# Will this change to a Trainium2 kernel pass its check?

The kernel runs 3 model parts in a row (falcon, hunyuan, whisper) on the 8 cores of one Trainium2 chip. It is written with Tile and Bass and kept as a source tree under src/, which a build step joins into one file. The check builds it, runs it in the instruction-level simulator with the race detector on, and compares the outputs with a reference. The source before the change passes.

## The change

~~~diff
--- a/src/common/layout.py
+++ b/src/common/layout.py
@@ -41,9 +41,9 @@
 EARLY = [(E1, R2 - 1568), (E2, E3)]
 HUNYUAN_KEPT = [(E3, SHARED[0])]
 HUNYUAN_BANKS = dict(
-    condT=(5,), modps=(6, 7, 3), b01ps=(5,), bqkvps=(6,), turnh=(4,), turnv=(0,),
+    condT=(5,), modps=(6, 3), b01ps=(5,), bqkvps=(6,), turnh=(4,),
     tp=(4, 5, 6, 7),
-    se=(0, 1, 2, 0, 1, 5), s=(0, 1), st=(2, 4), row=(7,), pv=(6,),
+    e=(0, 2),
     xot=(1, 2), mxt=(3,), acc=(0, 1, 2),
     cacc=(0, 1), cs=(3, 4, 7, 3, 0, 1, 4, 7), css=(2,), ctp=(5,), cpv=(6,), m2t=(2,), coacc=(0, 1, 7),
     mean=(3,), var=(4,), gps=(6, 7, 6), bps=(5,), xps=(6, 7),
--- a/src/falcon/plan.py
+++ b/src/falcon/plan.py
@@ -54,9 +54,9 @@
     loaded = k.load("guest", *plan_first(), [k.up_read[3][3]], prio=70)
     k.here, k.stored, k.down_base, k.down_pe, k.copied, k.added = {}, {}, {}, {}, {}, {}
     for s in range(NS):
-        ready = plan_down(k, s)
+        k.finished = plan_down(k, s)
         if s < NS - 1:
-            plan_gather(k, s, ready)
+            plan_gather(k, s, k.finished)
             plan_store(k, s)
     plan_ahead(k, loaded)
     k.plan.run()
--- a/src/hunyuan/ahead.py
+++ b/src/hunyuan/ahead.py
@@ -1,10 +1,11 @@
-from src.common.base import BF, F32
+from src.common.base import BF, F32, block
+from src.common.exchange import Block
 from src.common.planner import SEM_US, Later
-from src.hunyuan.attention import alloc_attention, keys_of, max_of, scores_of
-from src.hunyuan.config import D, E, KT, NT, SL
+from src.hunyuan.attention import alloc_attention, plan_attention
+from src.hunyuan.config import D, E, HALF, KT, M_TXT, NT, SL
 from src.common.weights import rows_along, rows_apart
 from src.hunyuan.cross import (
-    alloc_text, plan_text, text_bias, text_gain, text_gained, text_kv, text_turn, text_turned,
+    alloc_text, plan_text, text_bias, text_gain, text_gained, text_kv, text_share, text_turn, text_turned,
 )
 from src.hunyuan.mod import matvec_steps, mod_finish, plan_wmod, silu_steps
 from src.hunyuan.oproj import load_own_rows, square
@@ -12,12 +13,14 @@
     alloc_heads, alloc_norm, alloc_stats, ln_apply, qk_out, qk_turn, qkv_bias, qkv_matmul, rms_apply, rms_scale,
     stats_steps, turn_steps,
 )
-from src.hunyuan.vectors import bias_steps, early_vector_steps, head_vector_steps, plan_late_vectors
+from src.hunyuan.vectors import (
+    bias_steps, early_vector_steps, head_vector_steps, late_vector_steps, plan_late_vectors,
+)
 def receive(k):
     k.start()
     k.m01 = k.keep("mall22", [128, 8, 22])
     return [k.m01]
-def plan_ahead(k, f, loaded):
+def plan_ahead(k, f, loaded, gather_last):
     op, send = f.plan.op, f.plan.send
     f.plan.add_banks("tp", len(k.memory.banks["tp"]))
     alloc_stats(k)
@@ -56,8 +59,36 @@
             turned[t0 // 2].append(done)
     heads_out = plan_qkv(k, f, op, turned, bias)
     settled = f.settle("settle_parts", "all", f.copied[3, 3], 9.0, 8.5)
-    text = plan_text_kv(k, op, plan_loads(k, f, turned[NT // 2 - 1], settled), settled)
-    plan_maxima(k, op, heads_out, text)
+    loads = plan_loads(k, f, turned[NT // 2 - 1], settled)
+    gained = plan_text_kv(k, op, loads["text"], settled)
+    opened = op("h_open", {"pool": (0.9, lambda: open_first(k, f.outbuf[3]))}, [f.finished, f.here[2], sent, settled], 4, scope="h_open")
+    shared = send("h_share", lambda: text_share(k), [opened, gained], 4, 8.0)
+    send("gather3", gather_last, [shared], 6, 8.0)
+    plan_second(k, op, send, loads, opened)
+    plan_attention(k, op, send, f.plan.add_banks, heads_out, opened)
+def open_first(k, outbuf):
+    k.Kall = k.keep("Kall", [128, 8, 2, M_TXT], BF, "early")
+    k.Vall = k.keep("Vall", [128, 8, 2, 2, E + 1], BF, "early")
+    k.mixg = [k.keep(f"mixg{hf}", [HALF, 8, SL], BF, "early") for hf in range(2)]
+    k.m2, k.m345 = (k.keep(f"mall{n}", [128, 8, n]) for n in (11, 33))
+    k.exchange.open(Block([k.m2, k.Kall, k.Vall, *k.mixg, outbuf], 7))
+def plan_second(k, op, send, loads, opened):
+    def pair(name, steps, deps):
+        (pe, us, emit), (dve, us_out, out) = steps
+        a = op(name, {pe: (us, emit)}, deps, 63, opens="tp", scope=name)
+        return op(name + ".out", {dve: (us_out, out)}, [a], 8, closes=[a], scope=name)
+    cell = {}
+    def emit(n):
+        if not cell:
+            k.cols = [block(j) for j in range(33)]
+            cell["part"] = k.keep("part2", [128, KT])
+            cell["steps"] = matvec_steps(k, k.wm2, k.cols[0:KT], cell["part"][:], "tp")
+        return cell["steps"][n][2]()
+    steps = [("pe", 0.062 * KT, lambda: emit(0)), ("dve", 0.1, lambda: emit(1))]
+    done = pair("h_mod2", steps, [loads["w_mod2"]])
+    gather = lambda: k.exchange.broadcast(k.m2[:], cell["part"][:], "sent", repeat="R p t -> S p R t")
+    send("send_mod2", gather, [done, opened], 5, 5.0)
+    pair("h_late", late_vector_steps(k, "tp"), [loads["text"]])
 def plan_text_kv(k, op, loaded, settled):
     at = lambda name, engine, us, emit, deps, prio, **kw: op(
         f"h_text.{name}", {engine: (us, emit)}, deps, prio, scope="h_text", **kw)
@@ -77,8 +108,7 @@
         normed.append(at(f"norm{i}", "dve", 0.3, lambda i=i, cell=cell: rms_apply(k, k.kz[i][:], cell["ss"], k.kn[i][:]), [c], 5))
     tq = Later(lambda: k.bank("tp", [128, 2, 2, 128], BF, name="tkn"))
     a = at("gain", "pe", 0.3, lambda: text_gain(k, tq.open()), normed, 59, opens="tp")
-    at("gained", "act", 0.75, lambda: text_gained(k, tq), [a], 5, closes=[a])
-    return a
+    return at("gained", "act", 0.75, lambda: text_gained(k, tq), [a], 5, closes=[a])
 def plan_loads(k, f, turned, settled):
     def w_o():
         k.wo = square(k, "w_o", lambda src: rows_along(src, KT))
@@ -98,7 +128,7 @@
         ("w_cq", 4.0, w_cq, [*turned, f.down_pe[3, 0]]),
     ):
         last = ops[name] = f.load("h_" + name, size, emit, [last, *free], prio=61)
-    return ops["text"]
+    return ops
 def plan_qkv(k, f, op, turned, bias):
     def alloc():
         alloc_norm(k)
@@ -112,8 +142,8 @@
             f"h_{tag}.{what}", {engine: (us, emit)}, deps, prio, scope="h_" + tag, **kw)
         qk, vv = Later(lambda: f.acc("acc", (128, 2, SL), name="qk")), Later(lambda w=where: f.acc(w, (128, SL), name="vv"))
         tq, cell = Later(lambda: k.bank("tp", [128, 4, 128], BF, name="tq")), {}
-        def matmul(tt=tt, qk=qk, vv=vv):
-            qkv_matmul(k, tt, qk.open(), vv.open())
+        def matmul(kts, tt=tt, qk=qk, vv=vv):
+            qkv_matmul(k, tt, qk.opened(), vv.opened(), kts)
         def bias_out(tt=tt, qk=qk, vv=vv, cell=cell):
             cell["z"] = k.z.next()
             qkv_bias(k, tt, qk.tile, vv.tile, cell["z"])
@@ -122,20 +152,16 @@
         def apply(cell=cell):
             cell["zn"] = k.zn.next()
             rms_apply(k, cell["z"][:], cell["ss"], cell["zn"][:, :, 0:E])
-        a = at("mm", "pe", 2.95, matmul, [*turned[tt // 2], ready], 60 + tt, opens=("acc", where))
-        b = at("bias", "dve", 0.85, bias_out, [a, bias], 4, closes=[(a, "acc"), (a, where)])
+        deps, first, a = [*turned[tt // 2], ready], None, None
+        for lo in range(0, KT, 4):
+            kts = range(lo, min(lo + 4, KT))
+            a = at(f"mm{lo}", "pe", 0.27 * len(kts), lambda kts=kts, matmul=matmul: matmul(kts), [*deps, a], 60 + tt,
+                   opens=None if first else ("acc", where))
+            first = first or a
+        b = at("bias", "dve", 0.85, bias_out, [a, bias], 4, closes=[(first, "acc"), (first, where)])
         c = at("rms", "act", 1.65, scale, [b], 4)
         d = at("norm", "dve", 0.5, apply, [c], 3)
         e = at("turn", "pe", 0.3, lambda tq=tq, cell=cell: qk_turn(k, cell["zn"], tq.open()), [d], 52, opens="tp")
         out[tt] = at("out", "act", 0.8, lambda tt=tt, tq=tq: qk_out(k, tt, tq), [e], 3, closes=[e])
     return out
-def plan_maxima(k, op, out, text):
-    keys = keys_of(0)
-    for n in range(4):
-        for i in range(3 if n < 2 else 2):
-            u, s, tag = n, Later(lambda: k.bank("tp", [128, 512], F32, name="se")), f"max{n}{i}"
-            scores = lambda u=u, i=i, s=s: scores_of(k, k.units[u], i, keys, s.open())
-            b = op(f"h_{tag}", {"pe": (0.27, scores)}, [text, *(out[t] for t in (3 * (n // 2) + i, 2))], 58, opens="tp", scope="h_" + tag)
-            most = lambda u=u, i=i, s=s: max_of(k, k.units[u], i, 0, keys, s)
-            op(f"h_{tag}.dve", {"dve": (0.48, most)}, [b], 6 + n // 2, closes=[b], scope="h_" + tag)
 
--- a/src/hunyuan/attention.py
+++ b/src/hunyuan/attention.py
@@ -1,13 +1,10 @@
 from src.common.base import ALU, BF, F32, block
 from src.common.evacuate import ACT, copy
-from src.common.ordering import scoped
-from src.common.planner import in_order
+from src.common.planner import Later, act_us, mm_us
 from src.common.softmax import divide_by_sums, exp_shifted, row_max
 from src.common.tensor import chain, to_row
 from src.hunyuan.config import E, NT, SL, T
 def alloc_attention(k):
-    k.sps = k.ring("s", [128, 512], F32)
-    k.stps = k.ring("st", [128, 2, 512], F32)
     k.pt = k.ring("pt", [128, NT, 384], BF, 3)
     k.mix = k.ring("mix", [128, 3, SL], BF, 2)
     k.neg = k.ring("neg", [128, 3, 2], F32, 4)
@@ -16,60 +13,74 @@
     k.units = [{"id": (hf, h), "neg": k.neg.next()} for hf in range(2) for h in range(2)]
     for hf in range(2):
         k.units[2 * hf]["mix"] = k.units[2 * hf + 1]["mix"] = k.mix.next()
+def keys_of(part):
+    return range(T // 2, T) if part else range(0, T // 2)
 def scores_of(k, u, i, keys, s):
     (hf, h), n = u["id"], keys.stop - keys.start
     chain(k.nc, s[:, 0:n], [(k.qT[:, h, block(3 * hf + i)], k.kT[:, h, keys.start:keys.stop])])
 def max_of(k, u, i, part, keys, s):
     row_max(k.nc, u["neg"][:, i, part:part + 1], s[:, 0:keys.stop - keys.start], negate=True)
-def score_max(k, u, i, part, keys, s=None):
-    s = s or k.sps.next()
-    scores_of(k, u, i, keys, s)
-    max_of(k, u, i, part, keys, s)
-def max_row(k, u):
-    nc, (hf, h) = k.nc, u["id"]
-    row = k.bank("row", [128, 384], F32)
-    neg = k.negb.next()
-    nc.vector.tensor_tensor(neg[:], u["neg"][:, :, 0], u["neg"][:, :, 1], ALU.min)
+def least(k, u):
+    u["least"] = k.negb.next()
+    k.nc.vector.tensor_tensor(u["least"][:], u["neg"][:, :, 0], u["neg"][:, :, 1], ALU.min)
+def turn_least(k, u, row):
     for i in range(3):
-        to_row(nc, row[96:97, block(i)], neg[:, i:i + 1], k.ident)
-    copy(nc, ACT, k.qT[96:97, h, block(3 * hf, 3)], row[96:97, :])
-def exp_scores(k, u, pair):
-    nc, (hf, h) = k.nc, u["id"]
+        to_row(k.nc, row[96:97, block(i)], u["least"][:, i:i + 1], k.ident)
+def put_least(k, u, row):
+    hf, h = u["id"]
+    copy(k.nc, ACT, k.qT[96:97, h, block(3 * hf, 3)], row[96:97, :])
+def scores_turned(k, u, pair, st):
+    hf, h = u["id"]
+    for j in range(2):
+        chain(k.nc, st[:, j, 0:384], [(k.kT[:, h, block(2 * pair + j)], k.qT[:, h, block(3 * hf, 3)])])
+def exp_of(k, u, pair, st):
     if pair == 0:
         u["pt"] = k.pt.next()
-    st = k.stps.next()
-    for j in range(2):
-        chain(nc, st[:, j, 0:384], [(k.kT[:, h, block(2 * pair + j)], k.qT[:, h, block(3 * hf, 3)])])
-    exp_shifted(nc, u["pt"][:, 2 * pair:2 * pair + 2, :], st[:, :, 0:384])
-def weigh_values(k, u, i):
-    nc, (_, h) = k.nc, u["id"]
-    if i == 0:
-        u["pv"] = k.bank("pv", [128, 3, E + 1], F32)
-    chain(nc, u["pv"][:, i, :], [(u["pt"][:, t, block(i)], k.V[:, t, h, :]) for t in range(NT)])
-    if i == 2:
-        divide_by_sums(nc, u["mix"][:, :, E * h:E * h + E], u["pv"], k.rec.next()[:])
-def keys_of(part):
-    return range(T // 2, T) if part else range(0, T // 2)
-@scoped
-def self_attention(k, second, last):
-    def E_(n, pair):
-        exp_scores(k, k.units[n], pair)
-    def V(n, i):
-        weigh_values(k, k.units[n], i)
-    def M(n, part, i):
-        score_max(k, k.units[n], i, part, keys_of(part))
-    def R(n):
-        max_row(k, k.units[n])
-    def X(hf):
-        k.exchange.broadcast(k.mixg[hf][:], k.units[2 * hf]["mix"][:], "sent", alone=hf == 1,
-                             rearrange="R (S j) t f -> S (t j) R f", sizes={"j": 16, "t": 3})
-    for n in range(2):
+    exp_shifted(k.nc, u["pt"][:, 2 * pair:2 * pair + 2, :], st[:, :, 0:384])
+def weigh_values(k, u, i, pv):
+    _, h = u["id"]
+    chain(k.nc, pv[:, i, :], [(u["pt"][:, t, block(i)], k.V[:, t, h, :]) for t in range(NT)])
+def divide(k, u, pv):
+    _, h = u["id"]
+    divide_by_sums(k.nc, u["mix"][:, :, E * h:E * h + E], pv, k.rec.next()[:])
+def plan_attention(k, op, send, add_banks, out, opened):
+    add_banks("m", 2)
+    add_banks("e", len(k.memory.banks["e"]))
+    unit = lambda n: k.units[n]
+    def maximum(n, part, i):
+        s, keys, name = Later(lambda: k.bank("tp", [128, 512], F32, name="se")), keys_of(part), f"h_max{n}{part}{i}"
+        pe = lambda: scores_of(k, unit(n), i, keys, s.open())
+        ready = [out[3 * (n // 2) + i], out[5 if part else 2]]
+        a = op(name, {"pe": (mm_us(384), pe)}, ready, 56 + n, opens=("tp", "m"), scope=name)
+        most = lambda: max_of(k, unit(n), i, part, keys, s)
+        return op(name + ".dve", {"dve": (0.5, most)}, [a], 6 + n, closes=[(a, "tp"), (a, "m")], scope=name)
+    def shift(n, maxima):
+        row, tag = Later(lambda: k.bank("tp", [128, 384], F32, name="row")), f"h_least{n}"
+        a = op(tag, {"dve": (0.16, lambda: least(k, unit(n)))}, maxima, 2, scope=tag)
+        b = op(tag + ".pe", {"pe": (mm_us(128, 3), lambda: turn_least(k, unit(n), row.open()))}, [a], 40, opens="tp", scope=tag)
+        return op(tag + ".put", {"act": (0.47, lambda: put_least(k, unit(n), row))}, [b], 2, closes=[b], scope=tag)
+    def exponential(n, pair, ready):
+        st, tag = Later(lambda: k.bank("e", [128, 2, 512], F32, name="st")), f"h_exp{n}{pair}"
+        a = op(tag, {"pe": (mm_us(384, 2), lambda: scores_turned(k, unit(n), pair, st.open()))}, ready, 45 + n, opens="e", scope=tag)
+        return op(tag + ".act", {"act": (act_us(768), lambda: exp_of(k, unit(n), pair, st))}, [a], 5, closes=[a], scope=tag)
+    def values(n, exps):
+        pv, tag, last = Later(lambda: k.bank("tp", [128, 3, E + 1], F32, name="pv")), f"h_pv{n}", None
+        first = None
         for i in range(3):
-            score_max(k, k.units[n], i, 1, keys_of(1), k.bank("se", [128, 512], F32))
-        if n == 0:
-            second()
-            R(0)
-    jobs = dict(E=E_, R=R, M=M, V=V, X=X, L=last)
-    in_order("E00 R1 M202 E01 M210 E02 M211 E10 M212 V00 R2 M302 E11 V01 M310 E12 M311 V02", jobs)
-    in_order("M312 E20 V10 R3 E21 V11 E22 V12 X0 E30 V20 E31 V21 E32 L V22 V30 V31 V32 X1", jobs)
+            pe = lambda i=i: weigh_values(k, unit(n), i, pv.opened())
+            last = op(f"{tag}.{i}", {"pe": (0.28, pe)}, [*exps, last], 45.5 + n, opens=None if first else "tp", scope=tag)
+            first = first or last
+        return op(tag + ".div", {"dve": (0.65, lambda: divide(k, unit(n), pv))}, [last], 3, closes=[first], scope=tag)
+    divided, mixed = {}, []
+    for n in range(4):
+        parts = [maximum(n, part, i) for part in range(2) for i in range(3)]
+        ready = [shift(n, parts)] + ([divided[n - 3]] if n == 3 else [])
+        divided[n] = values(n, [exponential(n, pair, ready) for pair in range(3)])
+        if n % 2:
+            hf = n // 2
+            gather = lambda hf=hf: k.exchange.broadcast(
+                k.mixg[hf][:], unit(2 * hf)["mix"][:], "sent", alone=hf == 1,
+                rearrange="R (S j) t f -> S (t j) R f", sizes={"j": 16, "t": 3})
+            mixed.append(send(f"h_mix{hf}", gather, [divided[n - 1], divided[n], opened], 5, 5.0))
+    return mixed
 
--- a/src/hunyuan/mod.py
+++ b/src/hunyuan/mod.py
@@ -36,10 +36,10 @@
         late.append(Load(wb, [(wb[:], src[128:176, cols])]))
         out.append((wa, wb))
     return out, plan + late
-def matvec_steps(k, pieces, cols, part):
+def matvec_steps(k, pieces, cols, part, bank="modps"):
     nc, n, ps = k.nc, len(cols), []
     def multiply():
-        ps.append(k.bank("modps", [128, len(pieces) * n, 2], F32))
+        ps.append(k.bank(bank, [128, len(pieces) * n, 2], F32, name="modps"))
         for half, rows in ((0, 128), (1, 48)):
             accumulate(nc, [(ps[0][:, i * n + j, :], w[half][:, c], k.sil[0:rows, half, :], i + j + half == 0, half == 1)
                                for i, w in enumerate(pieces) for j, c in enumerate(cols)])
--- a/src/hunyuan/plan.py
+++ b/src/hunyuan/plan.py
@@ -1,20 +1,19 @@
-from src.common.base import ACTF, ALU, BF, F32, block
+from src.common.base import ACTF, ALU, BF, F32
 from src.common.evacuate import spread
 from src.common.exchange import Block
 from src.common.handover import Rows
 from src.common.weights import Weight, rows_apart
-from src.hunyuan.attention import self_attention
-from src.hunyuan.config import D, E, H, HALF, HID, HT, KT, M_TXT, NT, OWN, SL
+from src.hunyuan.config import D, E, H, HALF, HID, HT, KT, NT, OWN, SL
 from src.hunyuan.context import warm_pe
 from src.hunyuan.cross import (
-    alloc_cross, co_part, cq_group, cq_norm, cross_scores, cross_turn, cross_values, text_share, turn_mix2,
+    alloc_cross, co_part, cq_group, cq_norm, cross_scores, cross_turn, cross_values, turn_mix2,
 )
 from src.hunyuan.ffn import alloc_ffn, prepare_up, up_first, up_second
 from src.hunyuan.mod import mod_finish, mod_matvec, plan_wmod
 from src.hunyuan.norm2 import centre, deviation, gate_rows, own_gate, residual_rows, split_gate
 from src.hunyuan.oproj import o_group, residual_base, square, turn_mix
 from src.hunyuan.qkv import plan_wqkv
-from src.hunyuan.vectors import plan_early_vectors, turn_vectors
+from src.hunyuan.vectors import plan_early_vectors
 def plan_first(k):
     k.wm01, plan_m01 = plan_wmod(k, "wmod01", 0, 22 * 128, pieces=2)
     vectors = plan_early_vectors(k)
@@ -23,20 +22,6 @@
 def take_rows(k, outbuf, stored):
     k.x = [outbuf[t // 2].view(D, 4 * (t % 2), 4) for t in range(NT)]
     k.x_stored = stored
-def open_first(k, outbuf):
-    k.Kall = k.keep("Kall", [128, 8, 2, M_TXT], BF, "early")
-    k.Vall = k.keep("Vall", [128, 8, 2, 2, E + 1], BF, "early")
-    k.mixg = [k.keep(f"mixg{hf}", [HALF, 8, SL], BF, "early") for hf in range(2)]
-    k.m2, k.m345 = (k.keep(f"mall{n}", [128, 8, n]) for n in (11, 33))
-    k.exchange.open(Block([k.m2, k.Kall, k.Vall, *k.mixg, outbuf], 7))
-    text_share(k)
-def to_self_attention(k):
-    k.cols = [block(j) for j in range(33)]
-    part2 = k.keep("part2", [128, 11])
-    def second():
-        mod_matvec(k, k.wm2, k.cols[0:KT], part2[:])
-        k.exchange.broadcast(k.m2[:], part2[:], "sent", repeat="R p t -> S p R t")
-    self_attention(k, second, lambda: turn_vectors(k))
 def load_w_co(k, store):
     k.stream.after_arrival("w_co", [], k.mixg[1][:])
     store()
--- a/src/hunyuan/qkv.py
+++ b/src/hunyuan/qkv.py
@@ -41,8 +41,8 @@
     names = enumerate(("w_q", "w_k", "w_v"))
     k.wqkv = [Weight(k, "wqkv", rows_along(k.ins[name], KT), KT, SL, plus=3872 * i) for i, name in names]
     return [w.load(0) for w in k.wqkv]
-def qkv_matmul(k, tt, qk, vv):
-    for kt in range(KT):
+def qkv_matmul(k, tt, qk, vv, kts):
+    for kt in kts:
         lhs = k.hT[:, kt, block(tt)]
         accumulate(k.nc, [(qk[:, i, :], lhs, k.wqkv[i].row(kt), i == 0 and kt == 0, kt == KT - 1) for i in range(2)])
         k.nc.tensor.matmul(vv[:], lhs, k.wqkv[2].row(kt), start=kt == 0, stop=kt == KT - 1)
--- a/src/hunyuan/vectors.py
+++ b/src/hunyuan/vectors.py
@@ -1,5 +1,4 @@
 from src.common.base import ALU, BF, F32
-from src.common.ordering import scoped
 from src.common.stream import Load, rows_of
 from src.common.tensor import spread_row, to_column, turn
 from src.common.vectors import Stack, on_all_partitions, side_by_side
@@ -62,12 +61,14 @@
             gq, gk = (k.headT[:, j:j + 1] for j in (2 * i, 2 * i + 1))
             nc.vector.scalar_tensor_tensor(k.gk[0:E, i:i + 1], gq, SCALE, gk, ALU.mult, ALU.mult)
     return [("pe", 0.2, turn_rows), ("dve", 0.4, out)]
-@scoped
-def turn_vectors(k):
-    nc = k.nc
-    ps = k.bank("turnv", [128, 96], BF)
-    k.late.turn(k, ps)
-    k.vecT = k.keep("vecT", [128, 83])
-    nc.vector.tensor_copy(k.vecT[:], ps[:, 0:83])
-    nc.vector.tensor_scalar(k.vecT[:, 22:33], k.vecT[:, 22:33], 1.0, None, ALU.add)
+def late_vector_steps(k, bank):
+    nc, ps = k.nc, []
+    def turn_rows():
+        ps.append(k.bank(bank, [128, 96], BF, name="turnv"))
+        k.late.turn(k, ps[0])
+    def out():
+        k.vecT = k.keep("vecT", [128, 83])
+        nc.vector.tensor_copy(k.vecT[:], ps[0][:, 0:83])
+        nc.vector.tensor_scalar(k.vecT[:, 22:33], k.vecT[:, 22:33], 1.0, None, ALU.add)
+    return [("pe", 0.1, turn_rows), ("dve", 0.45, out)]
 
--- a/src/schedule.py
+++ b/src/schedule.py
@@ -15,11 +15,8 @@
     falcon.up_to_gelu(f)
     def ahead(*args):
         hunyuan.take_rows(h, f.outbuf, f.out)
-        return plan_ahead(h, *args)
+        return plan_ahead(h, *args, lambda: gather_last(f))
     falcon.down_and_out(f, lambda: receive(h), lambda: hunyuan.plan_first(h), ahead)
-    hunyuan.open_first(h, f.outbuf[3])
-    gather_last(f)
-    hunyuan.to_self_attention(h)
     hunyuan.load_w_co(h, lambda: falcon.store_last(f))
     hunyuan.to_x1(h)
     hunyuan.to_x2(h, lambda: load_ahead(w))
~~~

## Review

The diff moves exchange.open, gather3 and the rest of self-attention (part of its score maxima was already planned) from after k.plan.run() into the planned section of src/falcon/plan.py, and it adds k.finished. Starting from that hunk: in what order do plan_down, plan_gather, plan_store and plan_ahead come before k.plan.run(), and which tiles are set up there?

~~~text
$ cat -n src/falcon/plan.py | sed -n '1,80p'
1	from src.common.base import BF, ENG, P
2	from src.common.exchange import Block
3	from src.common.layout import KB
4	from src.common.norms import RowStats
5	from src.common.topology import arms
6	from src.falcon.attention import plan_attention, plan_exchange_mix
7	from src.falcon.config import DC, KD, NB, NS
8	from src.falcon.constants import plan_constants, plan_zero_scores
9	from src.falcon.down import make_outbuf, plan_down, plan_gather, plan_load_w_down, plan_store, store_ops
10	from src.falcon.ln1 import plan_ln1_qkv
11	from src.falcon.oproj import plan_ln2, plan_loads_o, plan_o_proj
12	from src.falcon.up import plan_load_w_up, plan_up
13	def up_to_gelu(k):
14	    k.w_up, k.ready_up, k.w_down, k.ready_down = {}, {}, {}, {}
15	    k.hid, k.hid_ready, k.up_read = {}, {}, {}
16	    k.h_mid = k.at("h", [P, 8, KD // 4 * P], BF, "h_mid", plus=8 * KB)
17	    k.h_in = k.at("h_in", [P, 8, KD // 2 * P], BF)
18	    k.mix_in = [k.at("mix_in", [P, 8, 2, P], BF, f"mix_in{s}", plus=s * 4 * KB) for s in range(NS)]
19	    k.h2 = [k.at("h2", [P, 4, 4, P], BF, f"h2_{s}", plus=s * 4 * KB) for s in range(NS)]
20	    k.st2 = [k.keep(f"st2_{s}", [P, 4, 6]) for s in range(NS)]
21	    k.stats2 = [RowStats(k.st2[s][:], k.keep(f"ln2_sums{s}", [P, 3])) for s in range(NS)]
22	    k.exchange.open(Block([k.h_mid, k.h_in, *k.mix_in, *k.h2, *k.st2], 21))
23	    plan_constants(k)
24	    plan_zero_scores(k)
25	    plan_ln1_qkv(k)
26	    plan_loads_o(k)
27	    k.junk = [(k.at("junk", [P, 512], BF, f"junk{n}", plus=n * KB), None) for n in range(2)]
28	    mix_src = [k.at("mix_src", [P, 2, 2, P], BF, f"mix_src{s}", plus=s * KB) for s in range(NS)]
29	    mixed = [plan_attention(k, j, mix_src[j // 2]) for j in range(NB)]
30	    sent = [plan_exchange_mix(k, s, mix_src[s], mixed[2 * s : 2 * s + 2]) for s in range(NS)]
31	    stats = [plan_o_proj(k, s, sent[s]) for s in range(NS)]
32	    k.h2_in = [plan_ln2(k, s, stats[s]) for s in range(NS)]
33	    qkv = lambda b: [k.k_done[b], k.q_done[b], k.v_done[b], k.v_done[b + 1]]
34	    plan_load_w_up(k, 0, k.x_read, 1.3, pace=k.k_done[4])
35	    plan_load_w_up(k, 2, [*k.x2_ready, k.x_done[1]], 1.4, pace=k.k_done[4])
36	    plan_load_w_up(k, 3, qkv(0) + qkv(2), 1.5, pace=k.k_done[4])
37	    plan_load_w_up(k, 1, qkv(4) + qkv(6), 1.6)
38	    for s in range(NS):
39	        after = [k.last_exp]
40	        if s:
41	            after.append(k.settle(f"settle_h2_{s - 1}", f"h2_{s - 1}", k.h2_in[s - 1], 8.0, 8.5))
42	        plan_up(k, s, [k.h2_in[s], k.o_done[2]], after)
43	    plan_load_w_down(k, 2, mixed, 1.7, pace=k.hid_ready[1][1])
44	    plan_load_w_down(k, 1, qkv(6), 1.8, pace=k.hid_ready[2][1])
45	    plan_load_w_down(k, 3, k.up_read[3][0:1], 1.9)
46	    plan_load_w_down(k, 0, k.up_read[3][1:2], 2.0)
47	    k.plan.run()
48	def down_and_out(k, receive, plan_first, plan_ahead):
49	    k.exchange.close()
50	    make_outbuf(k)
51	    k.recv = [k.at("recv", [P, 3, DC], BF, f"recv{s}", plus=s * 3 * KB) for s in range(NS)]
52	    tiles = receive()
53	    k.exchange.open(Block([*k.recv, *k.outbuf[: NS - 1], *tiles], 3 * NS + NS + len(tiles)))
54	    loaded = k.load("guest", *plan_first(), [k.up_read[3][3]], prio=70)
55	    k.here, k.stored, k.down_base, k.down_pe, k.copied, k.added = {}, {}, {}, {}, {}, {}
56	    for s in range(NS):
57	        ready = plan_down(k, s)
58	        if s < NS - 1:
59	            plan_gather(k, s, ready)
60	            plan_store(k, s)
61	    plan_ahead(k, loaded)
62	    k.plan.run()
63	def store_last(k):
64	    with k.nc.named_scope("store3"):
65	        for _, rank in arms(k.tc, ENG.SP):
66	            if rank == 0:
67	                for store in store_ops(k, NS - 1):
68	                    store()
~~~

The lines show that the old order ran plan_ahead and then k.plan.run() at line 62, after an exchange.open at line 53, and that the last value of ready belonged to the last s. Following plan_down, plan_gather and store_ops from line 9: what does plan_down return, and what do here, the gathers and outbuf[3] wait for in src/falcon/down.py?

~~~text
$ cat -n src/falcon/down.py | sed -n '1,80p'
1	from concourse import bass
2	from src.common.base import ALU, BF, F32, P
3	from src.common.evacuate import ACT
4	from src.common.exchange import Move
5	from src.common.handover import Rows
6	from src.common.layout import KB
7	from src.common.planner import Later, act_us, dve_us, mm_us
8	from src.common.topology import ALL_ENGINES, FAR_ENGINES, NEAR_ENGINES, xor_index
9	from src.common.weights import Weight, rows_apart
10	from src.falcon.config import DC, KF, NS
11	def plan_load_w_down(k, i, deps, prio, pace=None):
12	    def cols_of_peer(t, n):
13	        cols = bass.ds(xor_index(k.core.on(k.nc.sync) % 4, i) * DC, DC)
14	        return rows_apart(k.ins["w_down"][t * P : (t + n) * P, cols])
15	    key = ("w_up1", "w_down1", "w_down2", "w_up0")[i]
16	    k.w_down[i] = w = Weight(k, key, cols_of_peer, KF, DC, 4, whole=True, name=f"w_down{i}")
17	    plain = lambda part: lambda: k.stream.plain(w.load(part))
18	    k.ready_down[i] = [k.load(f"w_down{i}.{part}", 0.5, plain(part), deps, prio=prio, pace=pace) for part in range(4)]
19	def _matmuls(k, s, i, acc, f0=0, count=KF):
20	    hid = lambda f: k.hid[s][:, f, :]
21	    return k.w_down[i].moving(k.nc, acc.opened()[:], hid, ts=range(f0, f0 + count))
22	def _plan_own(k, s, bank, rest, waits):
23	    nc, tag = k.nc, f"down{s}"
24	    acc = Later(lambda: k.acc(bank, (P, DC), name="down"))
25	    def step(f0):
26	        pe = lambda: _matmuls(k, s, 0, acc, f0, 4)
27	        return f"{tag}.0.{f0}", mm_us(DC, 4), pe, [k.hid_ready[s][f0 // 4], k.ready_down[0][f0 // 4]]
28	    first, k.down_pe[s, 0] = k.plan.accumulate(bank, [step(f0) for f0 in range(0, KF, 4)], 50 + s, scope=tag)
29	    op, done, last = k.ops(tag), k.own[s], k.down_pe[s, 0]
30	    if s < NS - 1:
31	        final = lambda: nc.vector.tensor_tensor(done[:], acc[:], rest[:], ALU.add)
32	        return op(f"{tag}.final", {"dve": (0.1 + dve_us(DC), final)}, [last, *waits], 5, closes=[first])
33	    add = lambda: nc.vector.tensor_tensor(rest[:], acc[:], rest[:], ALU.add)
34	    added = op(f"{tag}.own", {"dve": (0.1 + dve_us(DC), add)}, [last, k.down_base[s]], 5, closes=[first])
35	    final = lambda: nc.vector.tensor_copy(done[:], rest[:])
36	    return op(f"{tag}.final", {"dve": (dve_us(DC), final)}, [added, *waits], 60)
37	def _plan_for_peer(k, s, i, bank, rest, waits):
38	    nc, tag = k.nc, f"down{s}"
39	    op, name = k.ops(tag), f"{tag}.{i}"
40	    acc = Later(lambda: k.acc(bank, (P, DC), name="down"))
41	    part = k.at("part", [P, DC], BF, f"part{s}_{i}", plus=(3 * s + i - 1) * DC * 2)
42	    def section():
43	        in_ = acc.open()[:]
44	        reads = [k.hid[s][:], k.w_down[i].chunks[0][0][:]]
45	        k.drain.run(f"down{s}_{i}", reads, [(lambda: _matmuls(k, s, i, acc), acc[:], ACT, part[:], part[:], in_)])
46	    k.down_pe[s, i] = a = op(name, {"pe": (mm_us(DC, KF), section)}, [*k.hid_ready[s], *k.ready_down[i]], 50 + s, opens=bank)
47	    b = op(name + ".copy", {"act": (act_us(DC), lambda: None)}, [a], 9, closes=[a])
48	    def plan(rank):
49	        return [Move.of(ALL_ENGINES if i == 1 else NEAR_ENGINES, part[:], [(rank ^ i, k.recv[s][:, i - 1, :])])]
50	    lag = 3.0 if s < NS - 1 else 16.0
51	    k.copied[s, i] = b
52	    c = k.send(name + ".send", lambda: k.exchange.deliver(plan, "all", [k.recv[s][:, i - 1, :]]), [b], 8, lag)
53	    add = lambda: nc.vector.tensor_tensor(rest[:], rest[:], k.recv[s][:, i - 1, :], ALU.add)
54	    return op(name + ".add", {"dve": (dve_us(DC), add)}, [c, *waits], 50 + s)
55	def plan_down(k, s):
56	    nc, tag = k.nc, f"down{s}"
57	    rest = k.at("rest", [P, DC], F32, f"rest{s}", plus=s * 2 * KB)
58	    add = lambda: nc.vector.tensor_tensor(rest[:], k.x2[s][:], k.b_down[:], ALU.add)
59	    k.down_base[s] = got = k.ops(tag)(f"{tag}.base", {"dve": (0.6, add)}, [k.hid_ready[s][0]], 50 + s)
60	    for i, bank in ((1, "acc"), (2, "s0"), (3, "acc")):
61	        k.added[s] = got = _plan_for_peer(k, s, i, bank, rest, [got])
62	    return _plan_own(k, s, "s1", rest, [got])
63	def make_outbuf(k):
64	    k.outbuf = [Rows(k.at("outbuf", [P, 8, DC], BF, f"outbuf{s}", plus=8 * s * KB)) for s in range(NS)]
65	    k.own = [k.at("own", [P, DC], BF, f"own{s}", plus=s * KB) for s in range(NS - 1)] + [k.outbuf[NS - 1][:, 0, :]]
66	def plan_gather(k, s, ready):
67	    gather = lambda: k.outbuf[s].share(k.exchange, k.own[s][:], "all")
68	    k.here[s] = k.send(f"gather{s}", gather, [ready], 5, (10.0, 11.0, 10.5)[s])
69	def gather_last(k):
70	    lanes = lambda rank, _: ALL_ENGINES if rank < 4 else FAR_ENGINES
71	    with k.nc.named_scope("gather3"):
72	        k.outbuf[NS - 1].to_rank0(k.exchange, k.own[NS - 1][:], lanes, group="sent")
73	def store_ops(k, s):
74	    def store(g):
75	        row = (2 * s + g) * P
76	        return lambda: k.outbuf[s].store(k.nc.sync, k.out[row : row + P, :], 4 * g, 4)
77	    return [store(g) for g in range(2)]
78	def plan_store(k, s):
79	    ops = enumerate(store_ops(k, s))
80	    lag = 2.5 if s < NS - 2 else 5.5
~~~

plan_down(3) returns down3.final, the DVE write of own[3] in outbuf[3] (lines 35-36, 65); gather_last uses group "sent" (line 72), while deliveries and earlier gathers use "all" (lines 52, 67). Following the diff's exchange.open and broadcast calls: how does src/common/exchange.py assign semaphores to an open block, close the former one and order waits per group?

~~~text
$ cat -n src/common/exchange.py | sed -n '1,80p'
1	from concourse import bass
2	from contextlib import ExitStack
3	from typing import NamedTuple, Sequence
4	from src.common.base import CHIP, NC
5	from src.common.topology import address_of, arms, mask_of, reaching
6	class Block(NamedTuple):
7	    tiles: list
8	    slots: int
9	class Move(NamedTuple):
10	    lanes: Sequence
11	    pieces: list
12	    @staticmethod
13	    def of(lanes, src, to):
14	        return Move(lanes, [(src, to)])
15	def arrivals(plan, rank):
16	    moves = [move for sender in range(NC) for move in plan(sender)]
17	    return sum(len(m.lanes) for m in moves if any(to == rank for _, dsts in m.pieces for to, _ in dsts))
18	class Group:
19	    def __init__(self, slot):
20	        self.slot, self.due, self.sources = slot, dict.fromkeys(range(NC), 0), {r: [] for r in range(NC)}
21	    def sent(self, rank, count, aps):
22	        self.due[rank] += count
23	        self.sources[rank] += aps
24	class Exchange:
25	    def __init__(self, tc, stack):
26	        self.tc, self.nc = tc, tc.nc
27	        self.cc = self.block = None
28	        stack.push(self._leave)
29	    def _leave(self, failed, *_):
30	        if failed is None:
31	            self.close()
32	    def open(self, block):
33	        self.close()
34	        self.block = ExitStack()
35	        opened = self.tc.collective(replica_groups=CHIP, sems=block.slots, shared_outs=[t[:] for t in block.tiles])
36	        self.cc = self.block.enter_context(opened)
37	        self.slots, self.groups = list(self.cc.sems), {}
38	    def close(self):
39	        if self.block is not None:
40	            for name in self.groups:
41	                self.settle(name)
42	            self.block.close()
43	        self.block = None
44	    def slot(self):
45	        return self.slots.pop(0)
46	    def _group(self, name):
47	        if name is None:
48	            return None, {}
49	        if name not in self.groups:
50	            self.groups[name] = Group(self.slot())
51	        return self.groups[name], dict(local_sem=self.groups[name].slot)
52	    def broadcast(self, out, src, group=None, alone=False, **pattern):
53	        slot = self.slot()
54	        group, local = self._group(group)
55	        count = self.cc.remote_dma_broadcast_einops(out, src, remote_sem=slot, **pattern, **local)
56	        for rank in range(NC) if group else ():
57	            group.sent(rank, self.nc.gpsimd.remote_dma_broadcast_local_sem_inc, [src])
58	        self.cc.wait_inc(slot, count, acquire=[out], block_collective=alone)
59	    def send(self, slot, plan, group=None, then=None, engines=()):
60	        group, local = self._group(group)
61	        seen = set()
62	        for arm, rank in arms(self.tc, *engines):
63	            taken, moves, sources = 0, [], []
64	            for lanes, pieces in plan(rank):
65	                mask = mask_of(lanes)
66	                assert not mask & taken, (rank, lanes)
67	                taken |= mask
68	                aimed = []
69	                for src, dsts in pieces:
70	                    to = [(dst, address_of(arm, core, lanes)) for core, dst in dsts]
71	                    aimed.append(([src], [bass.Dst(dst, rid=pa.rid, pnc=pa.pnc, write_sem=slot.sem) for dst, pa in to]))
72	                    sources.append(src)
73	                if len(aimed) == 1:
74	                    moves.append(bass.RemoteDMATransfer(dma_engine_mask=mask, srcs=aimed[0][0], dsts=aimed[0][1]))
75	                else:
76	                    how = dict(pieces=aimed, alu_op=bass.HOSTGEN_ALU_COPY)
77	                    moves.append(bass.RemoteDMATransfer(dma_engine_mask=mask, **how))
78	            if moves:
79	                self.cc.remote_dma_fused(moves, **local)
80	            if rank not in seen and group:
~~~

open() closes the former block first, settling every group, and slots are popped in emission order from the list at line 37; "sent" takes one slot at first use. The Block of open_first in the diff has 7. Continuing the same file from line 80: what do settle, deliver and the sender loop wait for?

~~~text
$ cat -n src/common/exchange.py | sed -n '80,125p'
80	            if rank not in seen and group:
81	                group.sent(rank, bin(taken).count("1"), sources)
82	            seen.add(rank)
83	            if then:
84	                then(rank)
85	    def deliver(self, plan, group, aps):
86	        slot, due = self.slot(), [arrivals(plan, rank) for rank in range(NC)]
87	        assert len(set(due)) == 1, due
88	        self.send(slot, plan, group)
89	        self.arrived(slot, due[0], aps)
90	    def pair(self, moves, group):
91	        by_parity = [moves(0), moves(1)]
92	        share = 16 // len(by_parity[0])
93	        def plan(rank):
94	            return [
95	                Move(range(n * share, (n + 1) * share), [(src, [(rank ^ flip, dst)]) for dst, src in pieces])
96	                for n, (flip, pieces) in enumerate(by_parity[rank % 2])
97	            ]
98	        self.deliver(plan, group, [dst for parity in by_parity for _, pieces in parity for dst, _ in pieces])
99	    def to_rank0(self, place, src, lanes=reaching, group=None, own=False, then=None, engines=()):
100	        slot = self.slot()
101	        senders = range(0 if own else 1, NC)
102	        def plan(rank):
103	            return [Move.of(lanes(rank, 0), src, [(0, place(rank))])] if rank in senders else []
104	        def arrived(rank):
105	            if rank == 0:
106	                self.arrived(slot, arrivals(plan, 0), [place(r) for r in senders])
107	                if then:
108	                    then()
109	        self.send(slot, plan, group, arrived, engines)
110	    def arrived(self, slot, count, aps):
111	        self.cc.wait_inc(slot, count, acquire=aps)
112	    def settle(self, name):
113	        group = self.groups[name]
114	        due, group.due = group.due, dict.fromkeys(range(NC), 0)
115	        if not any(due.values()):
116	            return
117	        sources, group.sources = group.sources, {r: [] for r in range(NC)}
118	        if len(set(due.values())) == 1:
119	            every = []
120	            for ap in (ap for r in range(NC) for ap in sources[r]):
121	                if not any(ap is one for one in every):
122	                    every.append(ap)
123	            self._settled(group, due[0], every)
124	            return
125	        for _, rank in arms(self.tc):
~~~

The exchange file shows that open() and broadcast() act at emission time, so the planner decides their order. Beginning from op, send, add_banks, settle and Later in the diff's ahead.py: how does src/common/planner.py pick the next operation, count bank use and release the banks that opens and closes name?

~~~text
$ cat -n src/common/planner.py | sed -n '50,129p'
50	        return self.op(name, {"sp": (mbytes / 0.29, emit)}, deps, prio, lag=2.3, pace=pace)
51	    def send(self, name, emit, deps, prio, lag):
52	        return self.op(name, {"pool": (0.5, emit)}, deps, prio, lag=lag, scope=name)
53	    def settle(self, name, group, sent, us, prio):
54	        a = self.op(name + ".wait", {name: (us, lambda: None)}, [sent], lag=0.0)
55	        return self.op(name, {"pool": (0.1, lambda: self.exchange.settle(group))}, [a], prio, scope=name)
56	    def _start(self, o, eng):
57	        ready = 0.0
58	        for d in o.deps:
59	            ready = max(ready, d.end + (d.lag if d.engine != eng else 0.0))
60	        for tag in o.opens:
61	            slot = self.slots[tag][self.turn[tag]]
62	            if slot is None:
63	                return None
64	            ready = max(ready, slot)
65	        return max(ready, self.clock.get(eng, 0.0))
66	    def _pick(self, avail):
67	        first, able = {}, {}
68	        for o in avail:
69	            found = [(s + cost, s, eng) for eng, (cost, _) in o.ways.items() if (s := self._start(o, eng)) is not None]
70	            if found:
71	                _, start, eng = min(found)
72	                able.setdefault(eng, []).append((start, o))
73	                first[eng] = min(first.get(eng, start), start)
74	        assert able, "planner: every available op waits for a PSUM bank, such as " + avail[0].name
75	        eng = min(first, key=first.get)
76	        start, o = min(
77	            ((start, o) for start, o in able[eng] if start <= first[eng] + 0.02), key=lambda so: (so[1].prio, so[1].seq)
78	        )
79	        return o, eng, start
80	    def run(self):
81	        waits, users, avail, held = {}, {}, [], {}
82	        for o in self.ops:
83	            pending = [d for d in o.deps if d.end is None]
84	            for d in pending:
85	                users.setdefault(d, []).append(o)
86	            if pending:
87	                waits[o] = len(pending)
88	            else:
89	                avail.append(o)
90	        self.ops = []
91	        while avail:
92	            o, eng, start = self._pick(avail)
93	            avail.remove(o)
94	            for tag in o.opens:
95	                turn = self.turn[tag]
96	                held[o, tag], self.slots[tag][turn] = turn, None
97	                self.turn[tag] = (turn + 1) % len(self.slots[tag])
98	            cost, emit = o.ways[eng]
99	            o.engine, o.end = eng, start + cost
100	            self.clock[eng] = o.end
101	            self.log.append((start, o.end, eng, o.name))
102	            o.last = emit()
103	            if o.pace:
104	                wait_for(self.tc, o.last, o.pace.last, "pacing")
105	            for opener, tag in o.closes:
106	                assert (opener, tag) in held, f"planner: {o.name} closes {opener.name}, which holds no bank"
107	                self.slots[tag][held.pop((opener, tag))] = o.end + SEM_US
108	            for u in users.get(o, ()):
109	                waits[u] -= 1
110	                if not waits[u]:
111	                    del waits[u]
112	                    avail.append(u)
113	        assert not waits, "planner: unreachable ops, such as " + next(iter(waits)).name
114	def in_order(words, jobs):
115	    for word in words.split():
116	        jobs[word[0]](*map(int, word[1:]))
117	class Background:
118	    def __init__(self, stream, units, clash, mark):
119	        self.stream, self.units, self.clash, self.mark = stream, units, clash, mark
120	        self.evacuate, self.pending = None, ""
121	        self.loads = []
122	    def run(self, names, load=True):
123	        for name in names.split():
124	            assert not self.clash(self.pending, name), (self.pending, name)
125	            with self.stream.nc.named_scope("bg_" + name):
126	                after = self.units.pop(name)()
127	            self.settle()
128	            self.evacuate, self.pending = after, name
129	            if self.loads and load:
~~~

The exchange and planner lines show that slots pop at emission, and that run() emits by modelled start, then prio; a closed bank frees at o.end plus SEM_US. open_first now allocates "early" tiles mid-run, and HUNYUAN_BANKS changed. Starting from the diff's layout.py hunk: where do EARLY, the other regions and the Falcon and Hunyuan PSUM banks lie?

~~~text
$ cat -n src/common/layout.py | sed -n '1,75p'
1	KB = 1024
2	END = 207 * KB + 512
3	SHARED = (209920, END)
4	FALCON = dict(
5	    w_up0=0, w_up1=16 * KB,
6	    x_late=0,
7	    h_in=16 * KB,
8	    w_o=32 * KB,
9	    mix_in=48 * KB,
10	    outbuf=32 * KB,
11	    own=76 * KB,
12	    h2=64 * KB,
13	    x2=80 * KB,
14	    mix_src=88 * KB,
15	    x=92 * KB, xn=100 * KB, h=108 * KB, w_qkv=124 * KB, v=148 * KB, ka=153 * KB, qa=161 * KB, pt=169 * KB,
16	    mix=181 * KB, junk=182 * KB,
17	    w_up2=92 * KB, w_up3=108 * KB, w_down1=124 * KB, w_down2=140 * KB, recv=156 * KB, part=168 * KB,
18	    rest=181 * KB,
19	)
20	FALCON_KEPT = [(189 * KB, SHARED[0])]
21	FALCON_BANKS = dict(acc=(0, 1), s0=(2,), s1=(3,), st=(4,), pv=(6, 7))
22	R4 = 0
23	R0 = R4 + 24640
24	R5 = R0 + 32768
25	E1 = R5 + 13824
26	R2 = E1 + 21440
27	R1 = R2 + 34144
28	R3 = R1 + 30976
29	E2 = R3 + 16896
30	E3 = E2 + 23904
31	HUNYUAN = dict(
32	    wmod01=R2, bm01r=R2 + 11264, wqkv=R2 + 16896, bqkvr=R2 + 28512, cond=R2 + 29568, hrows=R2 + 29920,
33	    bqkv=R2 - 1056, sq=R2 - 1568, ss=R2 - 1184, hT=R2, zn=R2 + 30048, wmod2=R3 + 9856, z=R3 + 5632,
34	    w_o=R1, w_cq=R0, w_co=R2, qT=R4, kT=R4 + 3072, V=R4 + 6144, pt=R4 + 8288, mix=R4 + 22112,
35	    memx=R3, wckv=R5 + 8192,
36	    wmod345=R0, p=R4, cpt=R4 + 4096, mix2=R4 + 7168, mix2T=R4 + 9984, q2=R4 + 12096, x2b=R4 + 13632, csq=R4 + 15744,
37	    qc=R5, cT=R5 + 3072, x2rows=R5 + 5184, rall=R5 + 8000, x2tok=R5 + 11072, cAll=R3,
38	    w_up=R1, part=R1 + 16896, w_down=R0, gate=R0 + 16896, hid=R0 + 22528,
39	    t4=R4, o=R4 + 5632, xb=R4 + 7168, u3=R4 + 17856, recv0=R1 + 25344, outg0=R1 + 28160, recv=R2, outg=R2 + 16896,
40	)
41	EARLY = [(E1, R2 - 1568), (E2, E3)]
42	HUNYUAN_KEPT = [(E3, SHARED[0])]
43	HUNYUAN_BANKS = dict(
44	    condT=(5,), modps=(6, 7, 3), b01ps=(5,), bqkvps=(6,), turnh=(4,), turnv=(0,),
45	    tp=(4, 5, 6, 7),
46	    se=(0, 1, 2, 0, 1, 5), s=(0, 1), st=(2, 4), row=(7,), pv=(6,),
47	    xot=(1, 2), mxt=(3,), acc=(0, 1, 2),
48	    cacc=(0, 1), cs=(3, 4, 7, 3, 0, 1, 4, 7), css=(2,), ctp=(5,), cpv=(6,), m2t=(2,), coacc=(0, 1, 7),
49	    mean=(3,), var=(4,), gps=(6, 7, 6), bps=(5,), xps=(6, 7),
50	    up=(0, 1, 2, 3, 4, 5), dn=(6, 7, 6, 0, 1, 2) + (0, 1) * 6,
51	)
52	WHISPER = dict(
53	    mem0=R2, mem1=R2 + 2560, mem2=R2 + 5120,
54	    memT=R1, w_up=R0, w_down=R2, w_coO=R0 + 22528, w_coC=R0 + 25088,
55	)
56	WHISPER_EARLY = [(E1, R2), (E2, E3), (R4 + 9280, R4 + 17856)]
57	WHISPER_BESIDE = [(R3, E2), (R1 + 7680, R1 + 16896), (R5, R5 + 11072), (R4 + 17856, R0), (R0 + 31744, R5),
58	                  (R0 + 16896, R0 + 22528), (R2 + 16896, R2 + 19712)]
59	WHISPER_BEHIND = [(R1 + 16896, R1 + 25344), (R0 + 26368, R0 + 31744), (R0 + 12800, R0 + 16896), (R4, R4 + 9280),
60	                  (R2 + 12800, R2 + 16896), (R2 + 19712, R1)]
61	WHISPER_KEPT = WHISPER_BESIDE + WHISPER_BEHIND
62	WHISPER_BANKS = dict(
63	    lnA=(5,), hT=(7, 5), b_qkv=(2,), xres=(3,), qk=(6,), v=(7,),
64	    qkT=(5,), qkcT=(7,), s=(6, 5, 7), sPT=(6,), smix=(5,),
65	    ahead=(2, 0, 1), memT=(0, 1), kv=(2, 3, 4), kv_late=(6, 7),
66	    x=(5, 6), gram=(7,),
67	    cqrows=(0,), cqgb=(5,), cq=(7,), cqT=(7,), cqcT=(5,),
68	    cs=(0, 3), PT=(0, 3, 1, 4), norm=(0,), co=(2,), coc=(5,),
69	    upgb=(4,), x2t=(7,), up=(0, 1, 2, 3, 4), dn=(7, 5, 0), ln3=(6,), red=(4,),
70	)
71	def _apart(what, spans):
72	    spans = sorted(spans)
73	    for (_, end), (start, _) in zip(spans, spans[1:]):
74	        assert end <= start, (what, end, start)
75	def _of(places, **sizes):
~~~

EARLY is 71232-91104 and 174688-198592; it meets own (77824), x2 (81920), part (172032) and rest (185344). Open hazards: h_open reusing bytes still read, seven slots, text_share before its V, new "e" banks (0,2) against acc/s0/s1, pt over w_down, out[3]/out[4] unnamed for units 0 and 1. From ahead.py's hunk: what do sent, settled, text loads and V text wait for?

~~~text
$ cat -n src/hunyuan/ahead.py | sed -n '20,99p'
20	def plan_ahead(k, f, loaded):
21	    op, send = f.plan.op, f.plan.send
22	    f.plan.add_banks("tp", len(k.memory.banks["tp"]))
23	    alloc_stats(k)
24	    def run(name, steps, deps, prio):
25	        for n, (engine, us, emit) in enumerate(steps):
26	            deps = [op(f"{name}.{n}", {engine: (us, emit)}, deps, prio, scope="h_" + name)]
27	        return deps[0]
28	    def at_once(name, steps, deps, prio):
29	        emit = lambda: [emit() for _, _, emit in steps]
30	        first = op(name, {steps[0][0]: (steps[0][1], emit)}, deps, prio, scope="h_" + name)
31	        return op(name + ".rest", {name: (sum(us + SEM_US for _, us, _ in steps[1:]), lambda: None)}, [first])
32	    part01, k.mod01 = k.keep("part01", [128, 22]), k.keep("mod01", [128, 22])
33	    silu = at_once("silu", silu_steps(k), [loaded], 50.3)
34	    matvec = matvec_steps(k, k.wm01, [slice(t, D, KT) for t in range(KT)], part01[:])
35	    share = at_once("matvec", matvec, [silu], 50.3)
36	    gather = lambda: k.exchange.broadcast(k.m01[:], part01[:], "all", repeat="R p t -> S p R t")
37	    sent = send("send_mod", gather, [share], 6, 5.0)
38	    vectors = at_once("vectors", early_vector_steps(k), [share], 50.4)
39	    heads = at_once("heads", head_vector_steps(k), [vectors], 50.4)
40	    bias = at_once("bias", bias_steps(k), [heads], 50.4)
41	    finish = lambda: mod_finish(k, k.m01[:], k.mod01[:], k.b01[:])
42	    mod = run("mod", [("dve", 0.7, finish)], [sent, vectors], 50.5)
43	    applied = []
44	    for tt in range(NT):
45	        stats = run(f"stats{tt}", stats_steps(k, tt), [f.here[tt // 2]], 51.0 + tt // 2)
46	        apply = lambda tt=tt: ln_apply(k, tt)
47	        applied.append(run(f"apply{tt}", [("dve", 0.6, apply)], [stats, *f.stored[tt // 2]], 51.1 + tt // 2))
48	    turned = {}
49	    for t0 in range(0, NT, 2):
50	        steps, deps, tag = turn_steps(k, t0, t0 + 1), [mod, *applied[t0:t0 + 2]], f"turn{t0}"
51	        turned[t0 // 2] = []
52	        for n in range(0, len(steps), 2):
53	            (pe, us, emit), (engine, us_out, out) = steps[n:n + 2]
54	            first = op(f"{tag}.{n}", {pe: (us, emit)}, deps, 52.5 + 0.1 * t0, opens="tp", scope="h_" + tag)
55	            done = op(f"{tag}.{n}.out", {engine: (us_out, out)}, [first], 4, closes=[first], scope="h_" + tag)
56	            turned[t0 // 2].append(done)
57	    heads_out = plan_qkv(k, f, op, turned, bias)
58	    settled = f.settle("settle_parts", "all", f.copied[3, 3], 9.0, 8.5)
59	    text = plan_text_kv(k, op, plan_loads(k, f, turned[NT // 2 - 1], settled), settled)
60	    plan_maxima(k, op, heads_out, text)
61	def plan_text_kv(k, op, loaded, settled):
62	    at = lambda name, engine, us, emit, deps, prio, **kw: op(
63	        f"h_text.{name}", {engine: (us, emit)}, deps, prio, scope="h_text", **kw)
64	    memory = at("alloc", "dve", 0.1, lambda: alloc_text(k), [settled], 4)
65	    turned, normed = [], []
66	    for g in range(2):
67	        tp = Later(lambda: k.bank("tp", [128, 4, 256], BF, name="ttp"))
68	        a = at(f"turn{g}", "pe", 0.55, lambda g=g, tp=tp: text_turn(k, g, tp.open()), [loaded, memory], 59, opens="tp")
69	        turned.append(at(f"turned{g}", "dve", 0.65, lambda g=g, tp=tp: text_turned(k, g, tp), [a], 5, closes=[a]))
70	    for i in range(2):
71	        kv, cell = Later(lambda: k.bank("tp", [128, 2, SL], F32, name="kv")), {}
72	        def scale(i=i, cell=cell):
73	            cell["ss"] = rms_scale(k, k.kz[i][:])
74	        a = at(f"kv{i}", "pe", 1.45, lambda i=i, kv=kv: text_kv(k, i, kv.open()), turned, 59, opens="tp")
75	        b = at(f"bias{i}", "dve", 0.6, lambda i=i, kv=kv: text_bias(k, i, kv), [a], 5, closes=[a])
76	        c = at(f"rms{i}", "act", 0.9, scale, [b], 5)
77	        normed.append(at(f"norm{i}", "dve", 0.3, lambda i=i, cell=cell: rms_apply(k, k.kz[i][:], cell["ss"], k.kn[i][:]), [c], 5))
78	    tq = Later(lambda: k.bank("tp", [128, 2, 2, 128], BF, name="tkn"))
79	    a = at("gain", "pe", 0.3, lambda: text_gain(k, tq.open()), normed, 59, opens="tp")
80	    at("gained", "act", 0.75, lambda: text_gained(k, tq), [a], 5, closes=[a])
81	    return a
82	def plan_loads(k, f, turned, settled):
83	    def w_o():
84	        k.wo = square(k, "w_o", lambda src: rows_along(src, KT))
85	        k.stream.section("w_o", [k.wo.loads()])
86	    def w_cq():
87	        k.wcq = square(k, "w_cq", rows_apart)
88	        k.stream.section("w_cq", [k.wcq.loads()])
89	    def w_mod2():
90	        k.wm2, plan_m2 = plan_wmod(k, "wmod2", 22 * 128, 11 * 128)
91	        k.stream.section("w_mod2", [plan_m2])
92	    def text():
93	        k.stream.section("text", [plan_text(k), plan_late_vectors(k)])
94	    last, ops = f.stored[2][1], {}
95	    for name, size, emit, free in (
96	        ("text", 4.0, text, [f.down_pe[3, 2]]), ("w_o", 4.0, w_o, []),
97	        ("own_rows", 0.3, lambda: load_own_rows(k, k.nc.sync), [settled]), ("w_mod2", 0.5, w_mod2, [f.added[3]]),
98	        ("w_cq", 4.0, w_cq, [*turned, f.down_pe[3, 0]]),
99	    ):
~~~

V text is written before gained, since bias precedes rms and norm (lines 75-80); sent and settled are Pool operations; the w_mod2 load follows f.added[3], and opened names here[2] but not here[0] or here[1]. exchange.py calls tc.collective and wait_inc(block_collective=...). Where does the library define their entry barrier, exit and block_collective?

~~~text
$ grep -rnE 'def collective|block_collective|shared_outs|def wait_inc' lib/concourse
(library or docs, not printed)
~~~

lib/concourse/tile.py: 607-716 describes a token-carrying wait and the executed last wait and names shared_outs, and 727-806 defines wait_inc, where a wait on a block's own slot (not a kept semaphore) without block_collective executes nothing itself. What must hold when a collective is entered and left in the middle of the planned stream, and which sends or reads does that ordering cover?

~~~text
$ cat -n lib/concourse/tile.py | sed -n '600,668p'
(library or docs, not printed)
~~~

The library lines (tile.py 636-666) say that Tile does not track the completion of a send with local_sem, and ask for an executed wait for such sends before the next REBASE and before any signal by which another core may overwrite their sources; settled, a dependency of h_open, calls exchange.settle (planner 53-55). Still open from the diff: None in deps and opens, the negb and rec ring sizes, the step count of matvec_steps, who else allocates in "early", and the slots text_share takes. Which lines of src define these?

~~~text
$ grep -rnE 'ring\("(negb|rec|mix|pt|z|zn|neg)"|self\.(opens|deps|closes)|opens=\(?\)?[,)]|opens=None|def (op|bank|keep|at|ring|text_share|_settled|opened|alloc_text)\(|(keep|alloc)\(.*"early"|"sent"[,)]|return \[\("pe"|M_TXT =|slots, self' src
src/hunyuan/cross.py:33:def alloc_text(k):
src/hunyuan/cross.py:34:    k.memT = k.keep("memT", [128, 8, M_TXT], BF, "early")
src/hunyuan/cross.py:35:    k.kz, k.kn = ([k.keep(f"{name}{i}", [128, 2, E], dtype, "early") for i in range(2)] for name, dtype in (("kz", F32), ("kn", BF)))
src/hunyuan/cross.py:36:    k.kc = k.keep("kc", [128, 2, M_TXT], BF, "early")
src/hunyuan/cross.py:37:    k.vc = k.keep("vc", [128, 2, 2, E + 1], BF, "early")
src/hunyuan/cross.py:40:def text_share(k):
src/hunyuan/cross.py:41:    k.exchange.broadcast(k.Kall[0:E], k.kc[0:E], "sent", repeat="R p h k -> S p R h k")
src/hunyuan/cross.py:42:    k.exchange.broadcast(k.Vall[:], k.vc[:], "sent", repeat="R p t h e -> S p R t h e")
src/hunyuan/norm2.py:54:    k.exchange.broadcast(k.x2tok[:], k.x2rows[:], "sent", rearrange="R (t j) (S n) -> S (R j) t n", sizes={"j": 16, "n": SL})
src/hunyuan/plan.py:27:    k.Kall = k.keep("Kall", [128, 8, 2, M_TXT], BF, "early")
src/hunyuan/plan.py:28:    k.Vall = k.keep("Vall", [128, 8, 2, 2, E + 1], BF, "early")
src/hunyuan/plan.py:29:    k.mixg = [k.keep(f"mixg{hf}", [HALF, 8, SL], BF, "early") for hf in range(2)]
src/hunyuan/plan.py:38:        k.exchange.broadcast(k.m2[:], part2[:], "sent", repeat="R p t -> S p R t")
src/hunyuan/plan.py:49:    k.x1T = k.keep("x1T", [128, KT, OWN], F32, "early")
src/hunyuan/plan.py:50:    k.x1b = k.keep("x1b", [128, KT, OWN], BF, "early")
src/hunyuan/plan.py:51:    k.mixT = k.keep("mixT", [128, KT, OWN], BF, "early")
src/hunyuan/plan.py:107:    k.exchange.broadcast(k.m345[:], part345[:], "sent", repeat="R p t -> S p R t")
src/hunyuan/plan.py:117:        k.exchange.broadcast(k.cAll[0][:, :, k0:k1, :], k.cT[:, 0, k0:k1, :], "sent", repeat="R p m t -> S p R m t")
src/hunyuan/plan.py:119:    k.exchange.broadcast(k.rall[:], k.rstd[:], "sent", repeat="R p t -> S p R t")
src/hunyuan/plan.py:120:    k.exchange.broadcast(k.cAll[1][:], k.cT[:, 1, :, :], "sent", repeat="R p m t -> S p R m t")
src/hunyuan/vectors.py:33:    return [("pe", 1.4, columns), ("dve", 0.2, out)]
src/hunyuan/vectors.py:45:    return [("pe", 0.4, spread), ("dve", 0.8, out)]
src/hunyuan/vectors.py:64:    return [("pe", 0.2, turn_rows), ("dve", 0.4, out)]
src/hunyuan/mod.py:27:    return [("pe", 0.3, columns), ("act", 1.8, tanh), ("dve", 0.7, multiply)]
src/hunyuan/attention.py:11:    k.pt = k.ring("pt", [128, NT, 384], BF, 3)
src/hunyuan/attention.py:12:    k.mix = k.ring("mix", [128, 3, SL], BF, 2)
src/hunyuan/attention.py:13:    k.neg = k.ring("neg", [128, 3, 2], F32, 4)
src/hunyuan/attention.py:14:    k.negb = k.ring("negb", [128, 3], BF, 4)
src/hunyuan/attention.py:15:    k.rec = k.ring("rec", [128, 3], F32, 2)
src/hunyuan/attention.py:64:        k.exchange.broadcast(k.mixg[hf][:], k.units[2 * hf]["mix"][:], "sent", alone=hf == 1,
src/hunyuan/ffn.py:66:                k.exchange.broadcast(k.recv[tt][:], part[:], "down" if tt else "sent", **how)
src/hunyuan/ffn.py:84:                k.outg[tt].share(k.exchange, o[:], "sent")
src/hunyuan/qkv.py:84:    k.z = k.ring("z", [128, 4, E], F32, 3)
src/hunyuan/oproj.py:14:    k.xown = k.keep("xown", [OWN, D], BF, "early")
src/whisper/frames.py:20:    k.memT[f] = k.keep(f"memT{f}", [128, NK, 128], BF, "early")
src/whisper/context.py:15:        tile = self.keep(name, shape, dtype, "early")
src/common/arena.py:15:    def bank(self, name, shape, dtype, bank):
src/common/arena.py:50:    def at(self, key, shape, dtype, name=None, plus=0):
src/common/arena.py:52:    def keep(self, name, shape, dtype, frame=None):
src/common/arena.py:56:    def ring(self, key, shape, dtype, n=1, frame=None):
(52 lines in all)
~~~

The listing gives negb four slots and rec two, text_share two broadcasts in "sent" (cross.py 40-42), and alloc_text and xown in "early" too; matvec_steps and None handling were not shown. The diff removes to_self_attention, turn_vectors, sps, stps and bank names. Does src/hunyuan still use any removed name, and how many steps does matvec_steps return?

~~~text
$ grep -rnE 'sps\b|stps|"turnv"|"row"|"pv"|"se"|"st"|"s"|score_max|self_attention|turn_vectors|open_first|max_row|qkv_matmul|def bank|matvec|return \[\(|return steps|\.cols\b|"modps"|ps\[0\]|(OWN|HALF|M_TXT|KT|NT|SL|E|T|D|OWN, HALF), .*= |k\.vecT = ' src/hunyuan
src/hunyuan/cross.py:55:    k.csps = k.ring("cs", [OWN, 2, M_TXT], F32)
src/hunyuan/cross.py:89:        s = k.csps.next()
src/hunyuan/config.py:2:T, D, H, E = 768, 1408, 16, 88
src/hunyuan/config.py:5:M_TXT, D_TXT = 256, 1024
src/hunyuan/plan.py:6:from src.hunyuan.attention import self_attention
src/hunyuan/plan.py:13:from src.hunyuan.mod import mod_finish, mod_matvec, plan_wmod
src/hunyuan/plan.py:17:from src.hunyuan.vectors import plan_early_vectors, turn_vectors
src/hunyuan/plan.py:26:def open_first(k, outbuf):
src/hunyuan/plan.py:33:def to_self_attention(k):
src/hunyuan/plan.py:34:    k.cols = [block(j) for j in range(33)]
src/hunyuan/plan.py:37:        mod_matvec(k, k.wm2, k.cols[0:KT], part2[:])
src/hunyuan/plan.py:39:    self_attention(k, second, lambda: turn_vectors(k))
src/hunyuan/plan.py:106:    mod_matvec(k, wm345, k.cols, part345[:])
src/hunyuan/vectors.py:29:                to_column(nc, ps[0][:, j:j + 1], k.bm01r[:, D * i + t:D * (i + 1):KT], k.ones)
src/hunyuan/vectors.py:31:        nc.vector.tensor_copy(k.b01[:, 0:KT], ps[0][:, 0:KT])
src/hunyuan/vectors.py:32:        nc.vector.tensor_scalar(k.b01[:, KT:22], ps[0][:, KT:22], 1.0, None, ALU.add)
src/hunyuan/vectors.py:33:    return [("pe", 1.4, columns), ("dve", 0.2, out)]
src/hunyuan/vectors.py:41:            spread_row(nc, ps[0][:, i, 0:c1 - c0], k.ones, k.bqkvr[:, c0:c1])
src/hunyuan/vectors.py:44:            nc.vector.tensor_copy(k.bqkv[:, c0:c1], ps[0][:, i, 0:c1 - c0])
src/hunyuan/vectors.py:45:    return [("pe", 0.4, spread), ("dve", 0.8, out)]
src/hunyuan/vectors.py:57:        turn(nc, [(ps[0][0:E, 0:20], k.hrows[:])], k.ident)
src/hunyuan/vectors.py:60:        nc.vector.tensor_copy(k.headT[:], ps[0][0:E, 0:20])
src/hunyuan/vectors.py:64:    return [("pe", 0.2, turn_rows), ("dve", 0.4, out)]
src/hunyuan/vectors.py:66:def turn_vectors(k):
src/hunyuan/vectors.py:68:    ps = k.bank("turnv", [128, 96], BF)
src/hunyuan/vectors.py:70:    k.vecT = k.keep("vecT", [128, 83])
src/hunyuan/mod.py:27:    return [("pe", 0.3, columns), ("act", 1.8, tanh), ("dve", 0.7, multiply)]
src/hunyuan/mod.py:39:def matvec_steps(k, pieces, cols, part):
src/hunyuan/mod.py:42:        ps.append(k.bank("modps", [128, len(pieces) * n, 2], F32))
src/hunyuan/mod.py:44:            accumulate(nc, [(ps[0][:, i * n + j, :], w[half][:, c], k.sil[0:rows, half, :], i + j + half == 0, half == 1)
src/hunyuan/mod.py:48:        ("dve", 0.3, lambda: nc.vector.tensor_reduce(part, ps[0][:], AXX, ALU.add)),
src/hunyuan/mod.py:51:def mod_matvec(k, pieces, cols, part):
src/hunyuan/mod.py:52:    for _, _, emit in matvec_steps(k, pieces, cols, part):
src/hunyuan/attention.py:9:    k.sps = k.ring("s", [128, 512], F32)
src/hunyuan/attention.py:10:    k.stps = k.ring("st", [128, 2, 512], F32)
src/hunyuan/attention.py:24:def score_max(k, u, i, part, keys, s=None):
src/hunyuan/attention.py:25:    s = s or k.sps.next()
src/hunyuan/attention.py:28:def max_row(k, u):
src/hunyuan/attention.py:30:    row = k.bank("row", [128, 384], F32)
src/hunyuan/attention.py:40:    st = k.stps.next()
(59 lines in all)
~~~

matvec_steps shows no second DVE step (mod.py 46-49 likely hold PE and line 48 DVE), and the printed uses of removed names lie in lines that the diff removes, though 40 of 59 lines were printed. The new qkv and value operations pass None in deps and opens. From planner.py's op, which the diff calls, how are None, opens, closes, prio and Later.opened treated?

~~~text
$ cat -n src/common/planner.py | sed -n '1,50p'
1	from src.common.ordering import under, wait_for
2	def mm_us(n, count=1):
3	    return count * max(n / 1950.0 + 0.0005, 0.026)
4	def act_us(n, scaled=False):
5	    return (0.27 if scaled else 0.18) + n / 1200.0
6	def dve_us(n, rate=1):
7	    return 0.07 + n / (960.0 * rate)
8	SEM_US = 0.12
9	class Op:
10	    __slots__ = ("name", "ways", "deps", "prio", "opens", "closes", "lag", "end", "seq", "engine", "last", "pace")
11	    def __init__(self, name, ways, deps, prio, opens, closes, lag, seq, pace):
12	        self.name, self.ways, self.prio, self.lag = name, ways, prio, lag
13	        self.opens = (opens,) if isinstance(opens, str) else opens or ()
14	        self.closes = [c if isinstance(c, tuple) else (c, c.opens[0]) for c in closes]
15	        self.deps = [d for d in (*deps, pace) if d is not None]
16	        self.seq, self.end, self.engine, self.last, self.pace = seq, None, None, None, pace
17	class Later:
18	    def __init__(self, make):
19	        self.make, self.tile = make, None
20	    def open(self):
21	        self.tile = self.make()
22	        return self.tile
23	    def opened(self):
24	        return self.open() if self.tile is None else self.tile
25	    def __getitem__(self, key):
26	        return self.tile[key]
27	class Planner:
28	    def __init__(self, tc, exchange, banks):
29	        self.tc, self.nc, self.exchange, self.ops = tc, tc.nc, exchange, []
30	        self.clock = {"sp": 0.9}
31	        self.slots, self.turn, self.log = {}, {}, []
32	        for tag, n in banks.items():
33	            self.add_banks(tag, n)
34	    def add_banks(self, tag, n):
35	        self.slots[tag], self.turn[tag] = [0.0] * n, 0
36	    def op(self, name, ways, deps=(), prio=0, opens=None, closes=(), lag=SEM_US, pace=None, scope=None):
37	        if scope:
38	            ways = {engine: (us, under(self.nc, scope, emit)) for engine, (us, emit) in ways.items()}
39	        one = Op(name, ways, deps, prio, opens, list(closes), lag, len(self.ops), pace)
40	        self.ops.append(one)
41	        return one
42	    def accumulate(self, tag, steps, prio, after=None, scope=None):
43	        first = prev = None
44	        for name, us, emit, deps in steps:
45	            opens = tag if first is None else None
46	            prev = self.op(name, {"pe": (us, emit)}, [prev or after, *deps], prio, opens=opens, scope=scope)
47	            first = first or prev
48	        return first, prev
49	    def load(self, name, mbytes, emit, deps=(), prio=0, pace=None):
50	        return self.op(name, {"sp": (mbytes / 0.29, emit)}, deps, prio, lag=2.3, pace=pace)
~~~

planner.py answers the question: line 13 turns opens=None into an empty tuple, line 15 drops None from deps, and opened() allocates once (23-24). Left open: the arena's packing of "early", gather0/gather1, which h_open does not name, and out[3]/out[4]. Does the changed kernel build, run clean in the race detector and match the reference?

## Verdict

1. The change moves exchange.open, gather3, text_share, the mod2 broadcast and the rest of self-attention into the planned run.
2. Before, run() had ended first. Now h_open waits for down3.final, gather2, send_mod and settle_parts. Line 36 of down.py follows every add of s=3; settle_parts waits for the part sends, and close() settles any later send in "all". Gather0 and gather1 are not named; the modelled order likely puts them earlier. This stays open, weighed small.
3. Slots: two in text_share, one each for gather3, mod2, mix0 and mix1, plus "sent", make the 7 of Block. text_share follows gained, which follows the bias, rms and norm operations.
4. Banks e=(0,2) span 0-3, shared with acc, s0 and s1. Exponentials need out[5]; out[4] is unnamed for units 0 and 1, but its matmuls have the lower prio, so it likely comes first. This weighs most: a late out[3] or out[4] would be a bad read.
5. pt has three slots, and unit 3 waits for divided[0]; negb has four. Each bank that the diff plans is closed by its reader; run() emits in dependency order.
6. None is dropped at planner.py line 15, and opens=None gives an empty tuple at line 13.
7. Packing of "early" in the new order was not read and stays open. No hazard was seen to fire, so the changed kernel likely passes.

Forecast: passes.

## The check

~~~text
tile_stack_falcon_hunyuan_whisper.py: 52 modules, 3644 lines
Relative error of output 0 in the simulator: 4.741e-03
Relative error of output 1 in the simulator: 5.486e-03
Relative error of output 2 in the simulator: 7.072e-03
1 passed
~~~

## What the pass rests on

The check passed, so out[3] and out[4] did come before their readers or were harmless. The wait on out[5] in attention.py's maximum is the one path from the last token tile to the maxima, shift and exponentials of unit 0. Who allocates and fills kT, qT and V in src/hunyuan, and is any part of them cleared beforehand?

~~~text
$ grep -rnE 'k\.kT|k\.qT|k\.V\b|def alloc_heads|def qk_out|alloc_heads|alloc_attention\(' src/hunyuan
src/hunyuan/attention.py:7:def alloc_attention(k):
src/hunyuan/attention.py:20:    chain(k.nc, s[:, 0:n], [(k.qT[:, h, block(3 * hf + i)], k.kT[:, h, keys.start:keys.stop])])
src/hunyuan/attention.py:31:    copy(k.nc, ACT, k.qT[96:97, h, block(3 * hf, 3)], row[96:97, :])
src/hunyuan/attention.py:35:        chain(k.nc, st[:, j, 0:384], [(k.kT[:, h, block(2 * pair + j)], k.qT[:, h, block(3 * hf, 3)])])
src/hunyuan/attention.py:42:    chain(k.nc, pv[:, i, :], [(u["pt"][:, t, block(i)], k.V[:, t, h, :]) for t in range(NT)])
src/hunyuan/ahead.py:13:    alloc_heads, alloc_norm, alloc_stats, ln_apply, qk_out, qk_turn, qkv_bias, qkv_matmul, rms_apply, rms_scale,
src/hunyuan/ahead.py:135:        alloc_heads(k)
src/hunyuan/ahead.py:136:        alloc_attention(k)
src/hunyuan/qkv.py:52:    k.nc.vector.tensor_tensor(k.V[:, tt, :, 0:E], by_head(vv[:]), by_head(k.bqkv[:, 2 * SL:3 * SL]), ALU.add)
src/hunyuan/qkv.py:55:def qk_out(k, tt, tq):
src/hunyuan/qkv.py:56:    copy(k.nc, ACT, k.qT[:, :, block(tt)], tq[:, 0:2, :])
src/hunyuan/qkv.py:57:    scale(k.nc, ACT, k.kT[:, :, block(tt)], tq[:, 2:4, :], k.gk[:, 0:1])
src/hunyuan/qkv.py:71:def alloc_heads(k):
src/hunyuan/qkv.py:73:    k.qT = k.at("qT", [128, 2, T], BF)
src/hunyuan/qkv.py:74:    k.kT = k.at("kT", [128, 2, T], BF)
src/hunyuan/qkv.py:75:    k.V = k.at("V", [128, NT, 2, E + 1], BF)
src/hunyuan/qkv.py:79:    nc.vector.memset(k.V[:, :, :, E:E + 1], 1.0)
~~~

This follows from alloc_heads and qk_out, imported from qkv.py in the diff's ahead.py. The point undecided is whether the key columns of tiles 3 to 5 hold any written value before qk_out reaches them. Which rows and columns of kT and V do the allocation and qk_out write in src/hunyuan/qkv.py?

~~~text
$ cat -n src/hunyuan/qkv.py | sed -n '44,100p'
44	def qkv_matmul(k, tt, qk, vv, kts):
45	    for kt in kts:
46	        lhs = k.hT[:, kt, block(tt)]
47	        accumulate(k.nc, [(qk[:, i, :], lhs, k.wqkv[i].row(kt), i == 0 and kt == 0, kt == KT - 1) for i in range(2)])
48	        k.nc.tensor.matmul(vv[:], lhs, k.wqkv[2].row(kt), start=kt == 0, stop=kt == KT - 1)
49	def qkv_bias(k, tt, qk, vv, z):
50	    qk = qk[:].rearrange("p a (h e) -> p (a h) e", e=E)
51	    k.nc.vector.tensor_tensor(z[:], qk, by_head(k.bqkv[:, 0:2 * SL]), ALU.add)
52	    k.nc.vector.tensor_tensor(k.V[:, tt, :, 0:E], by_head(vv[:]), by_head(k.bqkv[:, 2 * SL:3 * SL]), ALU.add)
53	def qk_turn(k, zn, tq):
54	    turn(k.nc, [(tq[:, i, :], zn[:, i, :]) for i in range(4)], k.ident)
55	def qk_out(k, tt, tq):
56	    copy(k.nc, ACT, k.qT[:, :, block(tt)], tq[:, 0:2, :])
57	    scale(k.nc, ACT, k.kT[:, :, block(tt)], tq[:, 2:4, :], k.gk[:, 0:1])
58	def by_head(rows):
59	    return rows.rearrange("p (a e) -> p a e", e=E)
60	def rms_scale(k, z):
61	    nc = k.nc
62	    rows, n = z.shape[0], z.shape[1]
63	    ss = k.ss.next()[0:rows, 0:n]
64	    for i in range(n):
65	        sq = k.sq.next()[0:rows, :]
66	        nc.scalar.activation(sq, z[:, i, :], ACTF.Square, accum_out=ss[:, i:i + 1])
67	    rsqrt_act(nc, ss, ss, 1.0 / E, k.eps)
68	    return ss
69	def rms_apply(k, z, ss, zn):
70	    k.nc.vector.tensor_tensor(zn, z, spread(ss, E), ALU.mult)
71	def alloc_heads(k):
72	    nc = k.nc
73	    k.qT = k.at("qT", [128, 2, T], BF)
74	    k.kT = k.at("kT", [128, 2, T], BF)
75	    k.V = k.at("V", [128, NT, 2, E + 1], BF)
76	    for zn in k.zn.tiles:
77	        nc.vector.memset(zn[:, :, E:128], 0.0)
78	        nc.vector.memset(zn[:, 2:4, 96:97], 1.0)
79	    nc.vector.memset(k.V[:, :, :, E:E + 1], 1.0)
80	def alloc_stats(k):
81	    k.hT, k.st = None, {}
82	    k.lnst = k.ring("lnst", [128, 27], F32, 4)
83	def alloc_norm(k):
84	    k.z = k.ring("z", [128, 4, E], F32, 3)
85	    k.zn = Turns([k.at("zn", [128, 4, 128], BF, plus=1024 * i) for i in range(4)])
86	    k.sq = k.ring("sq", [128, E], BF, 2)
87	    k.ss = k.ring("ss", [128, 4], F32, 4)
~~~

The order of operations per tile comes from plan_qkv in the diff. The point undecided is whether the maxima can be picked ahead of the last token tile. In the changed src/hunyuan/ahead.py, which waits and priorities stand before the operation that fills out[5]?

~~~text
$ cat -n src/hunyuan/ahead.py | sed -n '130,168p'
130	        last = ops[name] = f.load("h_" + name, size, emit, [last, *free], prio=61)
131	    return ops
132	def plan_qkv(k, f, op, turned, bias):
133	    def alloc():
134	        alloc_norm(k)
135	        alloc_heads(k)
136	        alloc_attention(k)
137	    ready = op("alloc", {"dve": (1.4, alloc)}, [f.down_pe[3, 3]], 4, scope="h_alloc")
138	    out = {}
139	    for tt in range(NT):
140	        tag, where = f"qkv{tt}", ("s0", "s1")[tt % 2]
141	        at = lambda what, engine, us, emit, deps, prio, tag=tag, **kw: op(
142	            f"h_{tag}.{what}", {engine: (us, emit)}, deps, prio, scope="h_" + tag, **kw)
143	        qk, vv = Later(lambda: f.acc("acc", (128, 2, SL), name="qk")), Later(lambda w=where: f.acc(w, (128, SL), name="vv"))
144	        tq, cell = Later(lambda: k.bank("tp", [128, 4, 128], BF, name="tq")), {}
145	        def matmul(kts, tt=tt, qk=qk, vv=vv):
146	            qkv_matmul(k, tt, qk.opened(), vv.opened(), kts)
147	        def bias_out(tt=tt, qk=qk, vv=vv, cell=cell):
148	            cell["z"] = k.z.next()
149	            qkv_bias(k, tt, qk.tile, vv.tile, cell["z"])
150	        def scale(cell=cell):
151	            cell["ss"] = rms_scale(k, cell["z"][:])
152	        def apply(cell=cell):
153	            cell["zn"] = k.zn.next()
154	            rms_apply(k, cell["z"][:], cell["ss"], cell["zn"][:, :, 0:E])
155	        deps, first, a = [*turned[tt // 2], ready], None, None
156	        for lo in range(0, KT, 4):
157	            kts = range(lo, min(lo + 4, KT))
158	            a = at(f"mm{lo}", "pe", 0.27 * len(kts), lambda kts=kts, matmul=matmul: matmul(kts), [*deps, a], 60 + tt,
159	                   opens=None if first else ("acc", where))
160	            first = first or a
161	        b = at("bias", "dve", 0.85, bias_out, [a, bias], 4, closes=[(first, "acc"), (first, where)])
162	        c = at("rms", "act", 1.65, scale, [b], 4)
163	        d = at("norm", "dve", 0.5, apply, [c], 3)
164	        e = at("turn", "pe", 0.3, lambda tq=tq, cell=cell: qk_turn(k, cell["zn"], tq.open()), [d], 52, opens="tp")
165	        out[tt] = at("out", "act", 0.8, lambda tt=tt, tq=tq: qk_out(k, tt, tq), [e], 3, closes=[e])
166	    return out
~~~

qkv.py lines 55-57 and 71-79 answer, with line 52: qk_out fills qT and kT one token tile at a time, qkv_bias fills V; alloc_heads presets only padding columns of zn and the ones column of V. ahead.py line 158 gives the projections prio 60 + tt, behind 56 + n of the maxima. With part 1 waiting for out[2] in place of out[5], which error does the check report?

In plan_attention the maxima of part 1 read key columns 384 to 767, which qk_out writes as out[3], out[4] and out[5]. For units 0 and 1 the name out[5] is the wait that keeps them, and through shift the exponentials, behind the last of these tiles. With out[2] in its place, the maxima have prio 56 + n against 60 + tt for the projections, so the planner likely emits their matmuls before qk_out of the last tile. They should read kT bytes that no one wrote through kT: a bad read.

~~~diff
--- a/src/hunyuan/attention.py
+++ b/src/hunyuan/attention.py
@@ -50,7 +50,7 @@
     def maximum(n, part, i):
         s, keys, name = Later(lambda: k.bank("tp", [128, 512], F32, name="se")), keys_of(part), f"h_max{n}{part}{i}"
         pe = lambda: scores_of(k, unit(n), i, keys, s.open())
-        ready = [out[3 * (n // 2) + i], out[5 if part else 2]]
+        ready = [out[3 * (n // 2) + i], out[2]]
         a = op(name, {"pe": (mm_us(384), pe)}, ready, 56 + n, opens=("tp", "m"), scope=name)
         most = lambda: max_of(k, unit(n), i, part, keys, s)
         return op(name + ".dve", {"dve": (0.5, most)}, [a], 6 + n, closes=[(a, "tp"), (a, "m")], scope=name)
~~~

Bad read: the simulator should stop at a part 1 score matmul of unit 0 on PE, whose kT columns of the last token tile are likely uninitialized or were last written through another tensor.

~~~text
tile_stack_falcon_hunyuan_whisper.py: 52 modules, 3644 lines
E   concourse.bass_interp.DeadlockException: Deadlock detected!
E   Tile st_468_11139 (needed by I-11140, InstMatmult from src/common/tensor.py:3) is waiting for a slot of tag 'offset=0 bytes=4096 bufs=1 align_bytes=32' of pool 'banks' (bufs=1); live tiles on the bytes of that tag's free slots: qk_456_11058.
E   If tiles on the same bytes must be live at the same time, give one of them other bytes, for example with offset= or a larger ring window.
Core 0 deadlocked waiting for tile slot st_468_11139 (space=PSUM, bytes=524288, tag=Some("offset=0 bytes=4096 bufs=1 align_bytes=32_banks_98")) in I-11140
(cores stuck: [0]; every core's waits and its program are in check.log)
1 failed
~~~

## Why

In src/hunyuan/attention.py, maximum makes part 1 wait for out[5], and shift passes that wait to the exponentials. Their st tiles in banks "e" (0,2) share PSUM banks with the qk tiles of "acc" (0,1), while planner.py counts slots separately per tag. With this wait the check passed; with out[2] instead, Tile's scheduler stopped the build: st_468_11139 waited while qk_456_11058 was live. The runs do not isolate what keeps the moved exchange.open, the seven slots or the "early" packing safe.

The forecast of a bad read of kT slipped by following the wait only to the keys; the wait also kept st off a live qk, and the simulator never ran.

In the source before the change and in the version that passed, exponentials followed the last token tile's qk_out; without that wait, st met a live qk.

Read before the verdict: src/falcon/plan.py:1-80, src/falcon/down.py:1-80, src/common/exchange.py:1-80, src/common/exchange.py:80-125, src/common/planner.py:50-129, src/common/layout.py:1-75, src/hunyuan/ahead.py:20-99, lib/concourse/tile.py:600-668, src/common/planner.py:1-50.
